# Will this change to a Trainium2 kernel pass its check?

The kernel runs 3 model parts in a row (gemma, jetmoe, whisper) on the 8 cores of one Trainium2 chip. It is written with Tile and Bass and kept as a source tree under src/, which a build step joins into one file. The check builds it, runs it in the instruction-level simulator with the race detector on, and compares the outputs with a reference. The source before the change passes.

## The change

~~~diff
--- a/src/common/stream.py
+++ b/src/common/stream.py
@@ -4,7 +4,7 @@
 class Place:
     def __init__(self, name, shape, dtype, sources):
         self.name, self.shape, self.dtype, self.sources = name, shape, dtype, sources
-        self.tile, self.span, self.released, self.pinned = None, None, False, False
+        self.tile, self.span, self.released, self.pinned, self.beside = None, None, False, False, None
     def __getitem__(self, index):
         assert self.tile is not None, f"{self.name} is used before the ring has room for it"
         return self.tile[index]
@@ -13,14 +13,15 @@
         self.tc, self.nc, self.arena = tc, tc.nc, arena
         self.base, self.size = arena.spans[span]
         self.cursor, self.turn = 0, 0
-        self.waiting, self.live = [], []
+        self.waiting, self.live, self.lent = [], [], None
         self.sems = [tc.alloc_semaphore(f"stream{n}") for n in range(SEMAPHORES)]
     def room(self, name, shape, dtype, pinned=False):
         place = self.load(name, shape, dtype)
         place.pinned = pinned
         return place
-    def load(self, name, shape, dtype, *sources):
+    def load(self, name, shape, dtype, *sources, beside=None):
         place = Place(name, shape, dtype, sources)
+        place.beside = beside
         self.waiting.append(place)
         return place
     def release(self, *places):
@@ -28,9 +29,18 @@
             p.released = True
         self.live = [p for p in self.live if not p.released]
         self.go_on()
+    def lend(self, span):
+        self.lent = self.arena.spans[span][0]
+        self.go_on()
     def go_on(self):
         while self.waiting:
             place = self.waiting[0]
+            if place.beside is not None:
+                if self.lent is None:
+                    return
+                place.tile = self.arena.raw(place.name, place.shape, place.dtype, self.lent + place.beside)
+                self._start(self.waiting.pop(0))
+                continue
             need = width(place.dtype)
             for n in place.shape[1:]:
                 need *= n
--- a/src/jetmoe/config.py
+++ b/src/jetmoe/config.py
@@ -10,6 +10,8 @@
 REST = CAP - 128
 BOTH = REST + SHARED - 128
 BLOCK = 384
+BESIDE = 3
+BRANCH = 12
 SLOT_TILES = ((0, 128), (128, REST))
 EPS = 1e-5
 CUTS = [(PARTS, 0, 128), (PARTS - 16, 128, WIDTH)]
--- a/src/jetmoe/experts.py
+++ b/src/jetmoe/experts.py
@@ -2,14 +2,15 @@
 from src.common.kernel import ACT
 from src.common.order import mm
 from src.common.pipeline import gated
-from src.jetmoe.config import BLOCK, CAP, D, FT, INNER, KT, SLOT_TILES
+from src.jetmoe.config import BESIDE, BLOCK, CAP, D, FT, INNER, KT, SLOT_TILES
 def load(k):
     gate_up, down = [], []
     for f in range(0, INNER, BLOCK):
         w = min(BLOCK, INNER - f)
-        for name in ("gate", "up"):
+        for n, name in enumerate(("gate", "up")):
+            beside = n * KT * BLOCK * 2 if f == BESIDE * BLOCK else None
             src = k.ins[f"jetmoe_w_{name}"][0].rearrange("(k p) f -> p k f", p=128)[:, :, f : f + w]
-            gate_up.append(k.stream.load(f"m_{name}", [128, KT, w], BF16, src))
+            gate_up.append(k.stream.load(f"m_{name}", [128, KT, w], BF16, src, beside=beside))
     for n in range(0, D, BLOCK):
         w = min(BLOCK, D - n)
         src = k.ins["jetmoe_w_down"][0].rearrange("(f p) d -> p f d", p=128)[:, :, n : n + w]
--- a/src/jetmoe/layer.py
+++ b/src/jetmoe/layer.py
@@ -3,9 +3,8 @@
 from src.common.kernel import ALU
 from src.common.order import Event
 from src.jetmoe import combine, dispatch, experts, overflow, shared
-from src.jetmoe.config import BLOCKS, CAP, CUTS, D, EPS, FT, KT, PARTS, TT, WIDTH
+from src.jetmoe.config import BLOCKS, BRANCH, CAP, CUTS, D, EPS, FT, KT, PARTS, TT, WIDTH
 SCATTERED, GATHERED = 8000, 6000
-BRANCH = 12
 class JetMoe:
     def __init__(self, k, gemma):
         self.k, self.gemma = k, gemma
@@ -32,6 +31,8 @@
         def stage(i, landed, recv):
             landed()
             yield from g.rows.last(i, recv)
+            if i == TT - 1:
+                k.stream.lend("send")
             x = g.rows.y0[0:PARTS, i, :]
             h = k.place("g_h", [128, WIDTH], BF16, at=768 * (i % 2))
             yield from rows.rms(k, h[0:PARTS, :], x, g.rows.st[4 + i], CUTS, D, EPS)
@@ -69,9 +70,9 @@
         yield self.shared
         yield from dispatch.taken(k, self.h_all, self.slots, self.gain, hgT)
         yield self.returned
+        yield from experts.hidden(k, hgT, self.blocks, hid, range(0, BRANCH))
         for send in self.send:
             k.nc.gpsimd.memset(send[:], 0.0)
-        yield from experts.hidden(k, hgT, self.blocks, hid, range(0, BRANCH))
         overflow.add(k, self.slots, self.h_all, self.gain, self.send)
         shared.load_rest(k, y[1])
         exchange = round3()
~~~

## Review

Nothing has been printed so far except the change itself, which places two expert weight loads one behind the other from the address of a span named send on. What does the ring in src/common/stream.py do when it starts a load, and on what does such a start wait?

~~~text
$ cat -n src/common/stream.py | sed -n '1,80p'
1	from src.common.arena import width
2	SEMAPHORES = 12
3	PACKET = 13000
4	class Place:
5	    def __init__(self, name, shape, dtype, sources):
6	        self.name, self.shape, self.dtype, self.sources = name, shape, dtype, sources
7	        self.tile, self.span, self.released, self.pinned = None, None, False, False
8	    def __getitem__(self, index):
9	        assert self.tile is not None, f"{self.name} is used before the ring has room for it"
10	        return self.tile[index]
11	class Stream:
12	    def __init__(self, tc, arena, span):
13	        self.tc, self.nc, self.arena = tc, tc.nc, arena
14	        self.base, self.size = arena.spans[span]
15	        self.cursor, self.turn = 0, 0
16	        self.waiting, self.live = [], []
17	        self.sems = [tc.alloc_semaphore(f"stream{n}") for n in range(SEMAPHORES)]
18	    def room(self, name, shape, dtype, pinned=False):
19	        place = self.load(name, shape, dtype)
20	        place.pinned = pinned
21	        return place
22	    def load(self, name, shape, dtype, *sources):
23	        place = Place(name, shape, dtype, sources)
24	        self.waiting.append(place)
25	        return place
26	    def release(self, *places):
27	        for p in places:
28	            p.released = True
29	        self.live = [p for p in self.live if not p.released]
30	        self.go_on()
31	    def go_on(self):
32	        while self.waiting:
33	            place = self.waiting[0]
34	            need = width(place.dtype)
35	            for n in place.shape[1:]:
36	                need *= n
37	            need = (need + 63) // 64 * 64
38	            at = self._past_pins(self.cursor, need)
39	            if at + need > self.size:
40	                at = self._past_pins(0, need)
41	            if any(at < p.span[1] and p.span[0] < at + need for p in self.live):
42	                return
43	            self.cursor = at + need
44	            place.span = (at, at + need)
45	            place.tile = self.arena.raw(place.name, place.shape, place.dtype, self.base + at)
46	            self.live.append(self.waiting.pop(0))
47	            if place.sources:
48	                self._start(place)
49	    def _past_pins(self, at, need):
50	        for p in sorted((p for p in self.live if p.pinned), key=lambda p: p.span):
51	            if at < p.span[1] and p.span[0] < at + need:
52	                at = p.span[1]
53	        return at
54	    def _start(self, place):
55	        t, done, n = place.tile, {}, 0
56	        sem = self.sems[self.turn % len(self.sems)]
57	        self.turn += 1
58	        with self.tc.tile_critical(name="stream", done=done):
59	            for s in place.sources:
60	                out, in_ = (s[0](t), s[1]) if isinstance(s, tuple) else (t[: place.shape[0]], s)
61	                for a, b in self._pieces(in_, place.dtype):
62	                    self.nc.sync.dma_start(out=out[:, a:b], in_=in_[:, a:b]).then_inc(sem, 16)
63	                    n += 1
64	            done[(sem, 16 * n)] = [t]
65	    @staticmethod
66	    def _pieces(source, dtype):
67	        rows = source.shape[1]
68	        if len(source.shape) < 3:
69	            return [(0, rows)]
70	        step = max(1, PACKET // (8 * source.shape[2] * width(dtype)))
71	        return [(a, min(a + step, rows)) for a in range(0, rows, step)]
~~~

Lines 43 to 48 and 62 of src/common/stream.py show that a ring load gets an address, joins live and starts its copies on nc.sync; a lent place would skip live. In src/jetmoe/layer.py, where is the send span read or written around the lend call?

~~~text
$ cat -n src/jetmoe/layer.py | sed -n '1,80p'
1	from src.common import rows
2	from src.common.arena import BF16
3	from src.common.kernel import ALU
4	from src.common.order import Event
5	from src.jetmoe import combine, dispatch, experts, overflow, shared
6	from src.jetmoe.config import BLOCKS, CAP, CUTS, D, EPS, FT, KT, PARTS, TT, WIDTH
7	SCATTERED, GATHERED = 8000, 6000
8	BRANCH = 12
9	class JetMoe:
10	    def __init__(self, k, gemma):
11	        self.k, self.gemma = k, gemma
12	        self.h_all = k.place("m_h_all", [128, TT, 2304], BF16)
13	        self.send = [k.place("m_send", [128, D], BF16, at=4096 * i) for i in range(TT)]
14	        self.recv = [k.place("m_recv", [128, D], BF16, at=4096 * i) for i in range(TT)]
15	        self.hsT = [k.place(f"m_hsT{m}", [128, 512], BF16) for m in range(2)]
16	        self.y1 = k.place("g_own", [PARTS, TT, WIDTH], BF16)
17	        self.ready = [Event() for _ in range(TT)]
18	        self.finished = [Event() for _ in range(TT)]
19	        self.shared, self.returned, self.quiet = Event(), Event(), False
20	    @property
21	    def gain(self):
22	        return self.gemma.cols[:, 36:54]
23	    def load(self):
24	        k = self.k
25	        self.w = shared.load(k)
26	        self.blocks, self.down = experts.load(k)
27	        self.sd = shared.load_down(k)
28	    def hush(self):
29	        self.quiet = True
30	    def take_over(self, round2):
31	        k, g = self.k, self.gemma
32	        def stage(i, landed, recv):
33	            landed()
34	            yield from g.rows.last(i, recv)
35	            x = g.rows.y0[0:PARTS, i, :]
36	            h = k.place("g_h", [128, WIDTH], BF16, at=768 * (i % 2))
37	            yield from rows.rms(k, h[0:PARTS, :], x, g.rows.st[4 + i], CUTS, D, EPS)
38	            arrived = round2.gather_rows(self.h_all[:, i, :], h[0:PARTS, :], BLOCKS)
39	            self.quiet = self.quiet and i < TT - 1
40	            yield 100, GATHERED
41	            arrived()
42	            k.line.fire(self.ready[i], 0)
43	        return stage
44	    def share(self):
45	        k, turned, hs = self.k, {}, None
46	        def turn(i):
47	            yield self.ready[i]
48	            while self.quiet:
49	                yield 0, 400
50	            turned[i] = yield from shared.turned(k, self.h_all, i, self.gain)
51	        yield from turn(0)
52	        for i in range(TT):
53	            if i + 1 < TT:
54	                yield from turn(i + 1)
55	            if hs is not None:
56	                yield from shared.back(k, hs, i - 1, self.hsT)
57	            hs = yield from shared.product(k, turned[i], i, self.w, self.slots)
58	        k.stream.release(self.w)
59	        k.line.fire(self.shared, 0)
60	        yield 0, 1000
61	        yield from shared.back(k, hs, TT - 1, self.hsT)
62	        k.line.fire(self.returned, 0)
63	    def main(self, round3):
64	        k = self.k
65	        hgT = k.place("m_hgT", [128, KT, CAP], BF16)
66	        hid = k.place("m_hidT", [128, FT, CAP], BF16)
67	        yT = k.place("m_yT", [128, KT, CAP], BF16)
68	        y = [k.place("m_y", [128, D], BF16, at=4096 * m) for m in range(2)]
69	        yield self.shared
70	        yield from dispatch.taken(k, self.h_all, self.slots, self.gain, hgT)
71	        yield self.returned
72	        for send in self.send:
73	            k.nc.gpsimd.memset(send[:], 0.0)
74	        yield from experts.hidden(k, hgT, self.blocks, hid, range(0, BRANCH))
75	        overflow.add(k, self.slots, self.h_all, self.gain, self.send)
76	        shared.load_rest(k, y[1])
77	        exchange = round3()
78	        yield from experts.hidden(k, hgT, self.blocks, hid, range(BRANCH, FT))
79	        yield from experts.shrink(k, hid, self.down, yT, y)
80	        for i in range(TT):
~~~

Where does src/ define the send span, and which lines name it?

~~~text
$ grep -rnE '"send"|spans|\.raw\(|arena\.' src
src/whisper/cross.py:23:        halves = [k.arena.bank((0, 1, 2, 4), [128, 384], F32) for _ in range(2)]
src/whisper/cross.py:35:    op = k.arena.bank((3,), [128, MINE], F32)
src/gemma/layer.py:15:        self.send = [k.place("send", [128, D], BF16, at=4608 * (i % 2)) for i in range(8)]
src/common/arena.py:12:    def __init__(self, tc, stack, spans):
src/common/arena.py:13:        self.tc, self.spans = tc, spans
src/common/arena.py:19:        offset, size = self.spans[name]
src/common/arena.py:25:        return self.raw(name, shape, dtype, offset + at)
src/common/stream.py:14:        self.base, self.size = arena.spans[span]
src/common/stream.py:45:            place.tile = self.arena.raw(place.name, place.shape, place.dtype, self.base + at)
src/common/consts.py:6:        place = arena.place
src/common/kernel.py:14:    def __init__(self, tc, stack, spans, ins, outs):
src/common/kernel.py:16:        self.arena = Arena(tc, stack, spans)
src/common/kernel.py:23:        return self.arena.place(name, shape, dtype, at)
src/common/kernel.py:25:        return self.arena.bank(ring, shape, dtype)
src/common/kernel.py:27:        return self.arena.bank((4,) if self.line.idle else (4, 5), shape, F32)
src/common/kernel.py:29:        return self.arena.bank(ring, shape, dtype)
src/common/kernel.py:45:        out = self.arena.bank((bank,), [128, columns], F32)
src/plan.py:23:def stack(spans, base, items):
src/plan.py:25:        spans[name] = (base, size)
src/plan.py:31:    for items in (CONSTS, ROWS, SLOTS, (("w_ckT", 4608), ("w_cv", 3840), ("send", 9216), ("recv", 18432))):
src/plan.py:40:    s["vec_rows"] = (s["send"][0], 256)
src/plan.py:43:    stack(s, stack(s, s["send"][0], (("m_send", 16384),)), (("o_w", 8192), ("o_pick", 3072)))
src/plan.py:46:    s["g_junk"] = (s["send"][0] + 4608, 4608)
~~~

The grep names src/plan.py lines 31 and 43: send is a base that m_send also uses. The grep did not show the sizes that the lent places use. What are BLOCK, KT, INNER, FT and CAP in src/jetmoe/config.py, so that the byte span of two lent blocks can be worked out?

~~~text
$ cat -n src/jetmoe/config.py | sed -n '1,40p'
1	from src.gemma.config import BLOCKS, PARTS, WIDTH
2	D = 2048
3	KT = D // 128
4	TT = 4
5	INNER = 2816
6	FT = INNER // 128
7	SHARED = 176
8	TOKENS = 512
9	CAP = 160
10	REST = CAP - 128
11	BOTH = REST + SHARED - 128
12	BLOCK = 384
13	SLOT_TILES = ((0, 128), (128, REST))
14	EPS = 1e-5
15	CUTS = [(PARTS, 0, 128), (PARTS - 16, 128, WIDTH)]
16	ALL8 = ("core_a", "core_b", "hbm")
17	SPEC = {
18	    "jetmoe_w_gate": (ALL8, None, None),
19	    "jetmoe_w_up": (ALL8, None, None),
20	    "jetmoe_w_down": (ALL8, None, None),
21	    "jetmoe_w_sg": (None, ALL8),
22	    "jetmoe_w_su": (None, ALL8),
23	    "jetmoe_w_sd": (ALL8, None),
24	    "jetmoe_gates": (None, ALL8),
25	}
~~~

src/plan.py line 31 puts recv directly after send (9216 bytes), and two blocks of 16 x 384 x 2 = 12288 bytes reach 24576, so recv bytes are shared too; line 43 puts m_send there. Hazards: the last readers of send and recv against the lent DMA; lent blocks against m_send. src/jetmoe/layer.py lines 74 and 78 call experts.hidden with ranges of f on either side of BRANCH. Which blocks does each call read and release in src/jetmoe/experts.py?

~~~text
$ cat -n src/jetmoe/experts.py | sed -n '1,70p'
1	from src.common.arena import BF16, F32
2	from src.common.kernel import ACT
3	from src.common.order import mm
4	from src.common.pipeline import gated
5	from src.jetmoe.config import BLOCK, CAP, D, FT, INNER, KT, SLOT_TILES
6	def load(k):
7	    gate_up, down = [], []
8	    for f in range(0, INNER, BLOCK):
9	        w = min(BLOCK, INNER - f)
10	        for name in ("gate", "up"):
11	            src = k.ins[f"jetmoe_w_{name}"][0].rearrange("(k p) f -> p k f", p=128)[:, :, f : f + w]
12	            gate_up.append(k.stream.load(f"m_{name}", [128, KT, w], BF16, src))
13	    for n in range(0, D, BLOCK):
14	        w = min(BLOCK, D - n)
15	        src = k.ins["jetmoe_w_down"][0].rearrange("(f p) d -> p f d", p=128)[:, :, n : n + w]
16	        down.append(k.stream.load("m_down", [128, FT, w], BF16, src))
17	    return [gate_up[n : n + 2] for n in range(0, len(gate_up), 2)], down
18	def hidden(k, hgT, blocks, hid, fs):
19	    for f in fs:
20	        b, at = divmod(f, 3)
21	        ps = k.acc([128, 2, CAP])
22	        product = [(ps[:, n, :], [(w[:, kt, at * 128 : at * 128 + 128], hgT[:, kt, :]) for kt in range(KT)]) for n, w in enumerate(blocks[b])]
23	        t = k.place("m_act", [128, CAP], F32, at=640 * (f % 2))
24	        yield from gated(k, k.gates, *product, ACT.Silu, t[:], hid[:, f, :], [hgT, *blocks[b], ps, t, hid], one_bank=True)
25	        if at == 2 or f == FT - 1:
26	            k.stream.release(*blocks[b])
27	def shrink(k, hid, down, yT, y):
28	    nc = k.nc
29	    for n in range(KT):
30	        b, at = divmod(n, 3)
31	        ps = k.acc([128, CAP])
32	        k.matmuls(ps[:], ((down[b][:, f, at * 128 : at * 128 + 128], hid[:, f, :]) for f in range(FT)))
33	        k.evac(yT[:, n, :], ps[:])
34	        yield mm(FT, CAP)
35	        if at == 2 or n == KT - 1:
36	            k.stream.release(down[b])
37	        if n % 4 == 1 and n > 4:
38	            yield from rows(k, yT, y, n - 5)
39	    yield 0, 400
40	    yield from rows(k, yT, y, KT - 4)
41	def rows(k, yT, y, n):
42	    for (at, w), out in zip(SLOT_TILES, y):
43	        ps = k.tr([128, 4, 128])
44	        for j in range(4):
45	            k.nc.tensor.transpose(ps[0:w, j, :], yT[:, n + j, at : at + w], k.consts.ident[:])
46	        k.evac(out[0:w, n * 128 : n * 128 + 512], ps[0:w].rearrange("p j d -> p (j d)"))
47	        yield 250
~~~

src/gemma/layer.py line 15 places eight send tiles in two slots of the send span. Which tiles in src/gemma/layer.py lie in send or recv?

~~~text
$ cat -n src/gemma/layer.py | sed -n '1,80p'
1	from src.common.arena import BF16
2	from src.common.order import Event
3	from src.common.pipeline import Semaphores
4	from src.gemma import attention, ffn, front, qkv, stages
5	from src.gemma.config import BLOCKS, D, FT, KT, TT
6	SCATTERED, GATHERED, EARLY = 8000, 6000, 2
7	class Gemma:
8	    def __init__(self, k):
9	        self.k = k
10	        self.front, self.rows = front.Front(k), stages.Rows(k)
11	        self.qT, self.kT = (k.place(n, [128, 2, 512], BF16) for n in ("g_qT", "g_kT"))
12	        self.v = k.place("g_v", [128, TT, 256], BF16)
13	        self.mixT = k.place("g_mixT", [128, 2, 512], BF16)
14	        self.hid = k.place("g_hid", [128, FT, 512], BF16)
15	        self.send = [k.place("send", [128, D], BF16, at=4608 * (i % 2)) for i in range(8)]
16	        self.recv = [k.place("recv", [128, D], BF16, at=4608 * (i % 4)) for i in range(8)]
17	        self.hT = k.place("g_hT", [128, TT, 8, 288], BF16)
18	        self.copies = Semaphores(k.tc, "copy", 3)
19	        self.ready = [Event() for _ in range(TT)]
20	        self.done = [Event() for _ in range(TT)]
21	    def load(self):
22	        k, s = self.k, self.k.stream
23	        w = lambda n: s.load(f"g_{n}", [128, KT, 256], BF16, k.ins[f"gemma_w_{n}"].rearrange("(k p) f -> p k f", p=128))
24	        self.front.load(0)
25	        self.front.load(1)
26	        self.wv = w("v")
27	        self.wk, self.wq = w("k"), w("q")
28	        self.front.load(2)
29	        self.front.load(3)
30	        self.front.room()
31	        self.wo = s.load("g_o", [128, 2, D], BF16, k.ins["gemma_w_o"].rearrange("(k p) d -> p k d", p=128))
32	    def load_vectors(self):
33	        self.gains = front.gains(self.k)
34	        self.tabs = qkv.tables(self.k)
35	    def prepare(self):
36	        self.cols = front.columns(self.k, self.gains)
37	        self.mask = attention.mask(self.k)
38	    def load_ffn(self):
39	        self.blocks, self.down = ffn.load_hidden(self.k), ffn.load_down(self.k)
40	    def attend(self, round1, meanwhile):
41	        k, f = self.k, self.front
42	        p = {}
43	        def group(g):
44	            for w, out in ((self.wk, self.kT), (self.wq, self.qT)):
45	                yield from qkv.rotated(k, w, f.xT[g], self.tabs, g, out)
46	        def rows_out(i):
47	            attention.mix(k, p[i], self.v, f.rs, i, self.mixT)
48	            yield 1000
49	            yield from ffn.to_rows(k, self.copies, self.mixT, lambda f, n: (self.wo[:, f, n : n + ffn.CHUNK], self.wo), i, self.send[i], range(D))
50	            landed = round1.scatter(self.recv[i][:], self.send[i][:])
51	            k.line.spawn(self.middle(i, landed, round1), rank=1, delay=SCATTERED)
52	        for i in (0, 1):
53	            f.squares(i)
54	            yield from f.transpose(i, self.cols)
55	            k.stream.release(f.x[i])
56	        f.scales(0)
57	        for i in (0, 1):
58	            yield from qkv.values(k, self.wv, f.xT[0], i, self.v)
59	        yield from qkv.fill(k, self.tabs, f.rs, 0)
60	        yield from group(0)
61	        for i in (2, 3):
62	            f.squares(i)
63	            yield from f.transpose(i, self.cols)
64	            k.stream.release(f.x[i])
65	        p.update(attention.weights(k, self.qT, self.kT, self.mask, (0, 1)))
66	        yield 600
67	        for i in (2, 3):
68	            yield from qkv.values(k, self.wv, f.xT[1], i, self.v)
69	        k.stream.release(self.wv)
70	        f.scales(1)
71	        yield from rows_out(0)
72	        yield from rows_out(1)
73	        yield from qkv.fill(k, self.tabs, f.rs, 1)
74	        yield from group(1)
75	        k.stream.release(self.wk, self.wq, *f.xT)
76	        yield from meanwhile(range(0, 4))
77	        p.update(attention.weights(k, self.qT, self.kT, self.mask, (2, 3)))
78	        yield 1200
79	        yield from meanwhile(range(4, 10))
80	        yield from rows_out(2)
~~~

Which rows in stages read recv?

~~~text
$ cat -n src/gemma/stages.py | sed -n '1,80p'
1	from src.common import rows
2	from src.common.arena import BF16, F32
3	from src.gemma.config import BLOCKS, D, EPS, PARTS, WIDTH
4	class Rows:
5	    def __init__(self, k):
6	        self.k = k
7	        place = lambda name, dtype, bytes_: [k.place(name, [PARTS, WIDTH], dtype, at=bytes_ * i) for i in range(4)]
8	        self.x, self.y0 = (k.place(n, [PARTS, 4, WIDTH], BF16) for n in ("g_own", "g_y0"))
9	        self.x1 = place("g_x1", F32, 1536)
10	        self.st = [k.place("g_row", [128, 8], F32, at=32 * i) for i in range(8)]
11	        self.gain = {}
12	        for n, name in enumerate(("a2", "m2")):
13	            self.gain[name] = k.place("g_gain", [PARTS, WIDTH], BF16, at=768 * n)
14	    def load(self):
15	        k = self.k
16	        rows.own(k, self.x, k.ins["gemma_x"], BLOCKS, WIDTH)
17	        for name, g in self.gain.items():
18	            rows.spread(k, g, k.ins[f"gemma_g_{name}"], BLOCKS, WIDTH)
19	            k.nc.vector.tensor_scalar_add(g[0:PARTS, :], g[0:PARTS, :], 1.0)
20	    def summed(self, i, recv):
21	        ps = self.k.fold([128, WIDTH])[0:PARTS, :]
22	        rows.fold(self.k, ps, recv, BLOCKS, WIDTH, D)
23	        return ps
24	    def middle(self, i, recv, cols, send):
25	        k = self.k
26	        new = self.x1[i][0:PARTS, :]
27	        y = self.summed(i, recv)
28	        yield from rows.residual(k, new, y, self.x[0:PARTS, i, :], self.gain["a2"][0:PARTS, :], self.st[i], D, EPS)
29	        h = k.place("g_h", [128, WIDTH], BF16, at=768 * (i % 2))
30	        yield from rows.rms(k, h[0:PARTS, :], new, self.st[i], [(PARTS, 0, WIDTH)], D, EPS)
31	        yield 100, 1800
32	        out = k.place("g_shard", [128, 288], BF16, at=576 * (i % 2))
33	        rows.shard(k, out[:], h[0:PARTS, :], cols.rearrange("p (b j) -> p j b", b=BLOCKS), BLOCKS, WIDTH)
34	        send(out[:])
35	    def last(self, i, recv):
36	        y = self.summed(i, recv)
37	        yield from rows.residual(
38	            self.k, self.y0[0:PARTS, i, :], y, self.x1[i][0:PARTS, :], self.gain["m2"][0:PARTS, :], self.st[4 + i], D, EPS)
~~~

rows.last reads its recv tile at its start, through rows.fold. src/gemma/layer.py line 80 ended with rows_out(2) and the second round was not shown. Which lines send the second round, fill tiles 4 to 7 of send and recv, and start the take_over stage?

~~~text
$ cat -n src/gemma/layer.py | sed -n '80,140p'
80	        yield from rows_out(2)
81	        yield from rows_out(3)
82	        k.stream.release(self.wo)
83	    def middle(self, i, landed, round1):
84	        k = self.k
85	        landed()
86	        arrivals = []
87	        send = lambda shard: arrivals.append(round1.gather(self.hT[:, i], shard))
88	        yield from self.rows.middle(i, self.recv[i], self.cols[:, 18:36], send)
89	        yield 300, GATHERED
90	        arrivals[0]()
91	        k.line.fire(self.ready[i], 0)
92	    def inner(self):
93	        args = (self.hT, self.blocks)
94	        yield self.ready[1]
95	        yield from ffn.hidden(self.k, None, *args, range(0, 3 * EARLY), range(0, 2), self.hid)
96	        yield self.ready[3]
97	        for b in range(FT // 3):
98	            tiles = range(2 if b < EARLY else 0, 4)
99	            yield from ffn.hidden(self.k, self.k.gates, *args, range(3 * b, 3 * b + 3), tiles, self.hid)
100	            self.k.stream.release(*self.blocks[b])
101	    def outer(self, round2, after, last):
102	        k = self.k
103	        for i in range(TT):
104	            send, recv = self.send[4 + i], self.recv[4 + i]
105	            yield from ffn.to_rows(k, self.copies, self.hid, self.down, i, send, range(D), i == TT - 1)
106	            landed = round2.scatter(recv[:], send[:])
107	            if i == TT - 1:
108	                last()
109	            k.line.spawn(after(i, landed, recv), rank=1, delay=SCATTERED)
~~~

src/common/arena.py line 25 places through raw at an offset. Which docs page tells how Tile handles a tile with an offset that overlaps an earlier tile?

~~~text
$ grep -rnE 'offset.*(overlap|tile)|overlap|tile_critical' docs
(library or docs, not printed)
~~~

The docs grep points to docs/trainium-docs/programming-models/02-tile.md line 48 on tiles placed by offset. For which accesses of overlapping tiles does Tile add waits, and what happens to an earlier tile that is used after a later one was written?

~~~text
$ cat -n docs/trainium-docs/programming-models/02-tile.md | sed -n '44,100p'
(library or docs, not printed)
~~~

The docs page says that, where tiles placed by offset overlap, the first write of one waits for the last use of those written before it on these bytes. src/gemma/layer.py line 109 spawns the stages with a rank. In what order does src/common/order.py resume generators, and does stage 2 issue its recv reads before stage 3 reaches the lend line?

~~~text
$ cat -n src/common/order.py | sed -n '1,80p'
1	from math import inf
2	GHZ = 1.95
3	def mm(count, columns):
4	    return count * max(columns / GHZ, 30)
5	class Event:
6	    def __init__(self):
7	        self.at = inf
8	class Timeline:
9	    def __init__(self):
10	        self.now, self.threads, self.stalls = 0.0, [], 0.0
11	        self.idle = None
12	    def spawn(self, stage, rank, delay=0.0):
13	        self.threads.append([self.now + delay, rank, stage])
14	    def fire(self, event, delay):
15	        event.at = self.now + delay
16	    @staticmethod
17	    def _ready(thread):
18	        return thread[0].at if isinstance(thread[0], Event) else thread[0]
19	    def run(self):
20	        while self.threads:
21	            soon = min(self._ready(t) for t in self.threads)
22	            assert soon < inf, "every stage waits for an event that no stage fires"
23	            if soon > self.now:
24	                self.stalls += soon - self.now
25	                if self.idle:
26	                    self.idle(soon - self.now)
27	                self.now = soon
28	            thread = min((t for t in self.threads if self._ready(t) <= self.now), key=lambda t: t[1])
29	            try:
30	                said = next(thread[2])
31	            except StopIteration:
32	                self.threads.remove(thread)
33	                continue
34	            if isinstance(said, Event):
35	                thread[0] = said
36	            else:
37	                cost, delay = said if isinstance(said, tuple) else (said, 0.0)
38	                self.now += cost
39	                thread[0] = self.now + delay
40	def run(stage):
41	    for _ in stage:
42	        pass
~~~

src/common/order.py line 28 takes, of the threads that are ready, the first listed one of the lowest rank, and stage 2 is spawned before stage 3. src/jetmoe/experts.py line 24 hands Place objects in a list to gated. Does src/common/pipeline.py issue the products' matmuls at once, and does its done list cover the weight tiles, lent ones included, for the memset that now follows?

~~~text
$ cat -n src/common/pipeline.py | sed -n '1,60p'
1	from src.common.kernel import ALU
2	from src.common.order import mm
3	def held(tiles):
4	    return [getattr(t, "tile", t) for t in tiles]
5	class Semaphores:
6	    def __init__(self, tc, name, sets):
7	        self.sets = [[tc.alloc_semaphore(f"{name}{n}{part}") for part in ("a", "b", "act", "out")] for n in range(sets)]
8	        self.turns = 0
9	    def next(self):
10	        n, use = self.turns % len(self.sets), self.turns // len(self.sets) + 1
11	        self.turns += 1
12	        return (*self.sets[n], use)
13	def group(k, out, pairs, sem):
14	    pairs = list(pairs)
15	    for n, (lhsT, rhs) in enumerate(pairs):
16	        last = k.nc.tensor.matmul(out, lhsT, rhs, start=n == 0, stop=n == len(pairs) - 1)
17	    last.then_inc(sem, 1)
18	    return len(pairs)
19	def gated(k, sems, gate, up, func, act, out, tiles, one_bank=False):
20	    nc = k.nc
21	    if sems is None:
22	        yield from gated_by_tile(k, gate, up, func, act, out)
23	        return
24	    a, b, acted, done, use = sems.next()
25	    with k.tc.tile_critical(name="gated", done={(done, 1): held(tiles)}):
26	        n = group(k, *gate, a) + group(k, *up, b)
27	        nc.scalar.wait_ge(b if one_bank else a, use)
28	        nc.scalar.activation(act, gate[0], func).then_inc(acted, 1)
29	        nc.vector.wait_ge(acted, use)
30	        nc.vector.wait_ge(b, use)
31	        nc.vector.tensor_tensor(out, act, up[0], ALU.mult).then_inc(done, 1)
32	    yield mm(n, gate[0].shape[-1])
33	def gated_by_tile(k, gate, up, func, act, out):
34	    for ps, pairs in (gate, up):
35	        yield from k.steps(ps, pairs, ps.shape[-1])
36	    k.nc.scalar.activation(act, gate[0], func)
37	    k.nc.vector.tensor_tensor(out, act, up[0], ALU.mult)
38	def copied(k, sems, ps, pairs, out, tiles):
39	    nc = k.nc
40	    a, _, _, done, use = sems.next()
41	    with k.tc.tile_critical(name="copied", done={(done, 1): held(tiles)}):
42	        n = group(k, ps, pairs, a)
43	        if sems.turns % 2:
44	            nc.scalar.wait_ge(a, use)
45	            nc.scalar.copy(out, ps).then_inc(done, 1)
46	        else:
47	            nc.vector.wait_ge(a, use)
48	            nc.vector.tensor_copy(out, ps).then_inc(done, 1)
49	    yield mm(n, ps.shape[-1])
~~~

gated lists held weight tiles under done, so the lent ones too. Shared bytes: two blocks of 12288 bytes reach 24576 from send, over send (9216) and most of recv. In the trace the memset now follows the last product of block 3.

## Verdict

1. The change puts block 3 (gate, up) on send and recv instead of the ring, and moves the m_send memset behind hidden(0..12).
2. send: the lent DMA is emitted behind the last scatter (src/gemma/layer.py line 106).
3. recv: stages.py line 22 reads it through rows.fold at the start of last; of the ready stages of one rank order.py line 28 runs the one spawned first, so recv tiles 4-7 are read before lend. Tile's offset rule makes the DMA wait.
4. m_send: block 3 covers f 9-11, emitted before the memset and overflow.add; gated line 25 lists held weight tiles, lent ones included, so the memset waits.
5. Waiting loads: the head blocks until lend, which precedes ready[3], hence shared and main. After lend the ring has fewer blocks to hold.
6. The risk that weighs most is step 3, and it comes out ordered.

Forecast: passes.

## The check

~~~text
tile_stack_gemma_jetmoe_whisper.py: 36 modules, 1667 lines
Relative error of output 0 in the simulator: 6.394e-03
Relative error of output 1 in the simulator: 7.468e-03
Relative error of output 2 in the simulator: 9.032e-03
1 passed
~~~

## What the pass rests on

The check passed, though the pass does not say why. The split at BRANCH = 12, which is older than the change, together with the moved memset puts the last reads of block 3, at f = 11, ahead of the memset and of the If in overflow.add. Does the kernel still build when f = 11 comes behind them?

BRANCH = 12 in src/jetmoe/config.py guards the lent bytes: block 3 serves f = 9 to 11, so its last use is traced ahead of the m_send memset and of the If in overflow.add, which writes m_send and o_w on the same bytes. With 11, the memset should wait for the last use of the lent tiles at f = 11, while that product is traced behind the If and the If behind the memset. The waits then close a cycle, which Tile's scheduler likely refuses at the build.

~~~diff
--- a/src/jetmoe/config.py
+++ b/src/jetmoe/config.py
@@ -11,7 +11,7 @@
 BOTH = REST + SHARED - 128
 BLOCK = 384
 BESIDE = 3
-BRANCH = 12
+BRANCH = 11
 SLOT_TILES = ((0, 128), (128, REST))
 EPS = 1e-5
 CUTS = [(PARTS, 0, 128), (PARTS - 16, 128, WIDTH)]
~~~

Deadlock at the build: the m_send memset waits for the tile slot of the lent m_gate or m_up, whose last product at f = 11 stands behind the If.

~~~text
tile_stack_gemma_jetmoe_whisper.py: 36 modules, 1667 lines
E   concourse.bass_interp.DeadlockException: Deadlock detected!
E   Tile m_send_66_197 (needed by I-3750, InstMemset from src/jetmoe/layer.py:75) is waiting for a slot of tag 'offset=42112 bytes=4096 bufs=1 align_bytes=32' of pool 'arena' (bufs=1); live tiles on the bytes of that tag's free slots: m_gate_417_3097.
E   Tile m_down_648_5429 (needed by I-9434, InstRemoteWaitInc from src/common/stream.py:68) is waiting for a slot of tag 'offset=115456 bytes=16896 bufs=1 align_bytes=32' of pool 'arena' (bufs=1); live tiles on the bytes of that tag's free slots: m_gate_419_3121, m_up_437_3340.
E   Tile m_down_655_5570 (needed by I-9481, InstRemoteWaitInc from src/common/stream.py:68) is waiting for a slot of tag 'offset=132352 bytes=16896 bufs=1 align_bytes=32' of pool 'arena' (bufs=1); live tiles on the bytes of that tag's free slots: m_gate_438_3352, m_up_437_3340.
E   Tile m_down_662_5711 (needed by I-9528, InstRemoteWaitInc from src/common/stream.py:68) is waiting for a slot of tag 'offset=149248 bytes=16896 bufs=1 align_bytes=32' of pool 'arena' (bufs=1); live tiles on the bytes of that tag's free slots: m_gate_438_3352, m_gate_446_3502, m_up_445_3490.
E   Tile m_down_663_5726 (needed by I-9533, InstRemoteWaitInc from src/common/stream.py:68) is waiting for a slot of tag 'offset=166144 bytes=16896 bufs=1 align_bytes=32' of pool 'arena' (bufs=1); live tiles on the bytes of that tag's free slots: m_gate_446_3502, m_up_453_3640.
E   Tile m_down_666_5783 (needed by I-9552, InstRemoteWaitInc from src/common/stream.py:68) is waiting for a slot of tag 'offset=183040 bytes=16896 bufs=1 align_bytes=32' of pool 'arena' (bufs=1); live tiles on the bytes of that tag's free slots: m_gate_454_3652, m_up_453_3640, m_up_455_3659.
E   If tiles on the same bytes must be live at the same time, give one of them other bytes, for example with offset= or a larger ring window.
Core 0 deadlocked waiting for tile slot m_send_66_197 (space=SB, bytes=524288, tag=Some("offset=42112 bytes=4096 bufs=1 align_bytes=32_arena_95")) in I-3750
Core 0 deadlocked waiting for tile slot m_down_648_5429 (space=SB, bytes=2162688, tag=Some("offset=115456 bytes=16896 bufs=1 align_bytes=32_arena_95")) in I-9434
Core 0 deadlocked waiting for tile slot m_down_655_5570 (space=SB, bytes=2162688, tag=Some("offset=132352 bytes=16896 bufs=1 align_bytes=32_arena_95")) in I-9481
Core 0 deadlocked waiting for tile slot m_down_662_5711 (space=SB, bytes=2162688, tag=Some("offset=149248 bytes=16896 bufs=1 align_bytes=32_arena_95")) in I-9528
Core 0 deadlocked waiting for tile slot m_down_663_5726 (space=SB, bytes=2162688, tag=Some("offset=166144 bytes=16896 bufs=1 align_bytes=32_arena_95")) in I-9533
Core 0 deadlocked waiting for tile slot m_down_666_5783 (space=SB, bytes=2162688, tag=Some("offset=183040 bytes=16896 bufs=1 align_bytes=32_arena_95")) in I-9552
(cores stuck: [0]; every core's waits and its program are in check.log)
1 failed
~~~

## Why

In the changed kernel, the first m_send tile starts at the address of the lent m_gate of block 3. By 02-tile.md, where SBUF tiles placed by offset overlap, the first write of one waits for the last use of those written before it on these bytes. With BRANCH = 12, the products f = 9 to 11, which read block 3, are traced before the m_send memset, and the check passed. With BRANCH = 11, f = 11 came behind the memset, overflow.add and round3, and the build deadlocked: m_send waited for bytes that a live m_gate held. The runs do not isolate which of these three closes the deadlock.

In these runs, the build held with the last reads of the earlier tiles under m_send traced before its memset, and failed with some traced behind it, overflow.add and round3.

Read before the verdict: src/common/stream.py:1-80, src/jetmoe/layer.py:1-80, src/jetmoe/config.py:1-40, src/jetmoe/experts.py:1-70, src/gemma/layer.py:1-80, src/gemma/stages.py:1-80, src/gemma/layer.py:80-140, docs/trainium-docs/programming-models/02-tile.md:44-100, src/common/order.py:1-80, src/common/pipeline.py:1-60.
